# Will this change to a Trainium2 kernel pass its check?

The kernel runs 3 model parts in a row (sana, mpt1b, qwenmoe) on the 8 cores of one Trainium2 chip. It is written with Tile and Bass and kept as a source tree under src/, which a build step joins into one file. The check builds it, runs it in the instruction-level simulator with the race detector on, and compares the outputs with a reference. The source before the change passes.

## The change

~~~diff
--- a/src/common/project.py
+++ b/src/common/project.py
@@ -1,3 +1,4 @@
+from src.common.ticks import wait
 def project(pe, out, lhs, rhs, rows, more=(), meanwhile=(), soon=()):
     n = len(rows)
     for k, r in enumerate(rows):
@@ -17,4 +18,11 @@
     for j, (a, b) in enumerate(more):
         last = pe.matmul(out[0:32], a, b, start=False, stop=j == len(more) - 1)
     return last
+def warm_up(e, c, n):
+    pe = e.nc.tensor
+    bank = e.acc.take(pe)
+    wait(pe, (e.dve, c.made))
+    for _ in range(n):
+        last = pe.matmul(bank.f32[:, 0:128], c.ident[:], c.ones[:], start=True, stop=True)
+    bank.free = ((e.pe, e.pe.mark(last)),)
 
--- a/src/sana/order.py
+++ b/src/sana/order.py
@@ -1,3 +1,4 @@
+from src.common.project import warm_up
 from src.mpt1b import columns, prepare as mprep
 from src.sana import down, inputs, mix, oproj, prepare, qkv, state, up
 ORDER = (1, 2, 3, 0)
@@ -7,6 +8,7 @@
     head = lambda n, t, *calls: A.__setitem__((n, t), qkv.head_columns(e, c, p, n, t, T[t], calls))
     normed = lambda t: N.__setitem__(t, inputs.normed(e, c, p, t))
     ready = lambda t: T.__setitem__(t, inputs.turned(e, c, p, k.gains, t, N[t]))
+    warm_up(e, c, 64)
     normed(0), k.gains.turn(e, c), normed(1)
     ready(0), ready(1), normed(2), head("k", 0), head("k", 1)
     k.more.turn(e, c)
~~~

## Review

The change adds warm_up, which takes a PSUM bank, waits on c.made and issues 64 matmuls before the first normed call. The first question is what order.py of sana does around the inserted line and which objects e, c, p and k it holds.

~~~text
$ cat -n src/sana/order.py | sed -n '1,60p'
1	from src.mpt1b import columns, prepare as mprep
2	from src.sana import down, inputs, mix, oproj, prepare, qkv, state, up
3	ORDER = (1, 2, 3, 0)
4	def attention(k):
5	    e, c, p, m = k.e, k.c, k.p, k.m
6	    T, A, qT, N = {}, {}, {}, {}
7	    head = lambda n, t, *calls: A.__setitem__((n, t), qkv.head_columns(e, c, p, n, t, T[t], calls))
8	    normed = lambda t: N.__setitem__(t, inputs.normed(e, c, p, t))
9	    ready = lambda t: T.__setitem__(t, inputs.turned(e, c, p, k.gains, t, N[t]))
10	    normed(0), k.gains.turn(e, c), normed(1)
11	    ready(0), ready(1), normed(2), head("k", 0), head("k", 1)
12	    k.more.turn(e, c)
13	    G = prepare.make_G(e, p, k.more)
14	    ready(2), normed(3), head("k", 2), head("v", 0), head("v", 1, lambda: ready(3))
15	    mprep.load_up(e, m, k.ins, 0, 8, [(e.dve, N[3])])
16	    head("v", 2), head("k", 3), head("v", 3)
17	    here = {}
18	    divided = lambda t: N.__setitem__(t, state.divided(e, p, t, [A["q", t], ksum]))
19	    turned = lambda t: qT.__setitem__(t, state.queries(e, c, p, t, N[t]))
20	    mixed = lambda t: here.__setitem__(t, mix.mixed(e, p, t, [bd, qT[t]]))
21	    a, b, c4, d = ORDER
22	    head("q", a)
23	    bd, ksum = state.states(e, c, p, [A["k", 3], A["v", 3]])
24	    divided(a)
25	    head("q", b, lambda: turned(a))
26	    divided(b)
27	    head("q", c4, lambda: mixed(a), lambda: turned(b))
28	    divided(c4)
29	    head("q", d, lambda: mixed(b), lambda: turned(c4))
30	    divided(d)
31	    k.phase0 = [e.pe.at()]
32	    e.stream.wait(e.nc.tensor, "s_b_out")
33	    mixed(c4)
34	    k.gw = up.fold_up(e, p, [G])
35	    turned(d)
36	    mixed(d)
37	    return here
38	def tail(k, here):
39	    e, c, p, m = k.e, k.c, k.p, k.m
40	    e.stream.wait(e.nc.vector, "s_xo", "m_own")
41	    C, x2, M, H, hid, x = {}, {}, {}, {}, {}, {}
42	    send = lambda t: x2.__setitem__(t, oproj.send_residual(e, c, p, t, C[t]))
43	    for t, before in zip(ORDER, (None, *ORDER)):
44	        C[t] = oproj.residual(e, c, p, t, here[t], [] if before is None else [lambda: send(before)])
45	    send(ORDER[-1])
46	    k.alibi = mprep.alibi(e, m, k.phase0)
47	    M = {t: up.merged(e, c, p, t, x2[t]) for t in ORDER[:2]}
48	    sent = lambda t: hid.__setitem__(t, up.send_hidden(e, c, p, t, H[t]))
49	    for t, before in zip(ORDER, (None, *ORDER)):
50	        H[t] = up.hidden(e, c, p, t, x2[t], k.gw, M[t], [] if before is None else [lambda: sent(before)])
51	        if t == ORDER[1]:
52	            e.nc.scalar.preload_act_table_set(k.ROOTS)
53	            M |= {t: up.merged(e, c, p, t, x2[t]) for t in ORDER[2:]}
54	    Ga = mprep.make_G(e, m, k.more, "mpt1b_g_a", [])
55	    gone = lambda t: x.__setitem__(t, columns.send(e, c, m, t, m.xT[t], C[t]))
56	    for i, (t, before) in enumerate(zip(ORDER, (None, *ORDER))):
57	        y = down.output(e, c, p, t, hid[t], [lambda: sent(ORDER[-1])] if before is None else [lambda: gone(before - 1)])
58	        mprep.load_up(e, m, k.ins, 8 + 2 * i, 10 + 2 * i, [e.pe.at()])
59	        if t:
60	            C[t - 1] = columns.centred(e, m, t - 1, p.y0[:, t, 0:256], y)
~~~

What does project.py look like before the change, and which imports does it hold, since warm_up uses wait from src.common.ticks?

~~~text
$ cat -n src/common/project.py | sed -n '1,40p'
1	def project(pe, out, lhs, rhs, rows, more=(), meanwhile=(), soon=()):
2	    n = len(rows)
3	    for k, r in enumerate(rows):
4	        for call in {n - 12: soon, n - 6: meanwhile}.get(k, ()):
5	            call()
6	        last = pe.matmul(out, lhs(k)[0:r], rhs(k)[0:r], start=k == 0, stop=k == n - 1 and not more)
7	    pairs = more() if callable(more) else more
8	    for i, (a, b) in enumerate(pairs):
9	        last = pe.matmul(out, a, b, start=False, stop=i == len(pairs) - 1)
10	    return last
11	def column_sums(pe, out, G, rhs, rows, more=()):
12	    n = len(rows)
13	    for k, r in enumerate(rows):
14	        i = k % 4
15	        o = out[32 * i:32 * i + 32]
16	        last = pe.matmul(o, G[0:r, k, :], rhs(k)[0:r], start=k < 4, stop=k + 4 >= n and not (more and i == 0))
17	    for j, (a, b) in enumerate(more):
18	        last = pe.matmul(out[0:32], a, b, start=False, stop=j == len(more) - 1)
19	    return last
~~~

Where are the accumulator bank pool, c.made, c.ident and c.ones set and used over the whole of src?

~~~text
$ grep -rnE '\.made|\.ident|\.ones|\.acc\b|acc=' src
src/mpt1b/down.py:13:        bank = e.acc.take(pe)
src/mpt1b/down.py:29:    bank = e.acc.take(pe)
src/mpt1b/down.py:32:        last = pe.matmul(out, c.ident[:], m.got[t][:, r, :], start=r == 0, stop=r == 7)
src/mpt1b/mix.py:4:    bank = e.acc.take(pe)
src/mpt1b/up.py:14:        bank = e.acc.take(pe)
src/mpt1b/qkv.py:10:    bank = e.acc.take(pe)
src/mpt1b/qkv.py:22:    bank = e.acc.take(pe)
src/mpt1b/oproj.py:9:    bank = e.acc.take(nc.tensor)
src/qwenmoe/tokens.py:24:        last = nc.tensor.matmul(bank.f32[0:B, 0:1], q.sq[:, i, :], c.ones[:, 0:1], start=i == 0, stop=i == KT - 1)
src/qwenmoe/tokens.py:36:    qk, val = e.acc.take(pe), e.acc.take(pe)
src/qwenmoe/soften.py:16:        d = dve.mark(v.tensor_scalar(out=q.dg[:, h, :], in0=q.ident16, scalar1=q.pb[:, h, S:S + 1], scalar2=None, op0=ALU.mult))
src/qwenmoe/scores.py:24:            last = pe.transpose(bank.f32[0:B, P * i:P * i + P], q.st[:, j, h, :], c.identf[:])
src/qwenmoe/prepare.py:27:        last = pe.transpose(bank.bf16[:, P * i:P * i + P], blocks[:, i, :], c.ident[:])
src/qwenmoe/oproj.py:8:    bank = e.acc.take(pe)
src/qwenmoe/oproj.py:13:        last = pe.matmul(out[:, P * j:P * j + P], q.mine[:, j, :], c.ident[:], start=False, stop=j == 1, skip_group_check=True)
src/sana/down.py:9:    bank = e.acc.take(nc.tensor)
src/sana/inputs.py:25:            last = pe.transpose(bank.bf16[0:ROWS[k], P * (k - lo):P * (k - lo) + P], src, c.ident[:])
src/sana/inputs.py:28:        wait(eng, (e.pe, m), (e.dve, gains.made))
src/sana/state.py:11:        last = pe.matmul(total.f32[:, 0:HEADS], c.ones[:], p.kN[:, t, :], start=t == 0, stop=t == TILES - 1)
src/sana/state.py:20:    wait(v, (e.pe, e.pe.mark(last)), (e.dve, c.made))
src/sana/up.py:25:    bank = e.acc.take(nc.tensor)
src/sana/qkv.py:10:    bank = e.acc.take(nc.tensor)
src/sana/oproj.py:12:    bank = e.acc.take(nc.tensor)
src/sana/oproj.py:15:                   [(c.ones[0:1, :], p.b_out[:, 0, :])], meanwhile)
src/schedule.py:30:        self.q.ident16 = self.c.ident[0:16, 0:16]
src/common/turn.py:7:        last = e.nc.tensor.transpose(bank.bf16[0:n, 128 * i:128 * i + r], src, c.ident[0:r, 0:r])
src/common/norm.py:30:    turned = e.pe.mark(nc.tensor.transpose(bank.bf16[:, 0:128], md, c.ident[:]))
src/common/arena.py:16:        self.nc, self.placed, self.made = nc, [], []
src/common/arena.py:30:        self.made.append(self.nc.alloc_sbuf_tensor_at(name, list(shape), dtype, offset=self.base + lo))
src/common/arena.py:31:        return self.made[-1]
src/common/gains.py:19:        wait(pe, (e.dve, c.made))
src/common/gains.py:21:        pe.transpose(main.bf16[:, 0:n], rows[:], c.ident[0:n, 0:n])
src/common/gains.py:25:                last = pe.matmul(rest.f32[0:96, at:at + 1], ends[:, i, :].rearrange("o (p j) -> o p j", j=2)[:, :, j], c.ones[0:1, 0:1], start=True, stop=True)
src/common/gains.py:29:            self.made = e.dve.mark(v.tensor_copy(out[0:96, n:n + 2 * len(long)], rest.f32[0:96, 0:2 * len(long)]))
src/common/gains.py:30:        main.free = rest.free = ((e.dve, self.made),)
src/common/gains.py:35:        wait(engine, start, (e.dve, self.made))
src/common/consts.py:9:        self.identf = shelf.put("identf", [P, P], F32, 0, 6)
src/common/consts.py:10:        self.ident = shelf.put("ident", [P, P], BF, 0, 7)
src/common/consts.py:11:        self.ones = shelf.put("ones", [P, P], BF, 0, 6)
src/common/consts.py:14:        zero = pool.mark(nc.gpsimd.memset(self.identf[:], 0.0))
(47 lines in all)
~~~

The grep placed c.ident and c.ones in src/common/consts.py and showed 40 of 47 lines, so the place where c.made is set was not shown. Which engines write ident, ones and identf, and what does c.made mark?

~~~text
$ cat -n src/common/consts.py | sed -n '1,50p'
1	from concourse import mybir
2	from src.common.ticks import wait
3	BF, F32 = mybir.dt.bfloat16, mybir.dt.float32
4	ALU, ACT, AX = mybir.AluOpType, mybir.ActivationFunctionType, mybir.AxisListType.X
5	P = 128
6	class Consts:
7	    def __init__(self, e, shelf):
8	        nc, pool, dve = e.nc, e.pool, e.dve
9	        self.identf = shelf.put("identf", [P, P], F32, 0, 6)
10	        self.ident = shelf.put("ident", [P, P], BF, 0, 7)
11	        self.ones = shelf.put("ones", [P, P], BF, 0, 6)
12	        self.blocks = shelf.put("blocks", [P, P], F32, 0, 1)
13	        self.eps = shelf.put("eps", [P, 2], F32, 0, 6)
14	        zero = pool.mark(nc.gpsimd.memset(self.identf[:], 0.0))
15	        wait(nc.gpsimd, (pool, zero))
16	        self.ready = pool.mark(nc.gpsimd.affine_select(
17	            out=self.identf[:], in_=self.identf[:], compare_op=ALU.not_equal, fill=1.0, base=0, pattern=[[-1, P]], channel_multiplier=1))
18	        nc.vector.memset(self.ones[:], 1.0)
19	        nc.vector.memset(self.eps[:, 0:1], 1e-5)
20	        nc.vector.memset(self.eps[:, 1:2], 1e-6)
21	        nc.vector.memset(self.blocks[:], 0.0)
22	        wait(nc.vector, (pool, self.ready))
23	        self.made = dve.mark(nc.vector.tensor_copy(self.ident[:], self.identf[:]))
24	        wait(nc.vector, (dve, self.made))
25	        for i in range(4):
26	            s = slice(32 * i, 32 * i + 32)
27	            self.made = dve.mark(nc.vector.memset(self.blocks[s, s], 1.0))
~~~

The first results left open how wait and mark count and who takes banks. Where are the classes with take, mark, at and wait defined, and which lines use free?

~~~text
$ grep -rnE 'def (take|mark|at|wait|turn|put|prepare|peek|__init__)\b|\.free\b' src/common
src/common/turn.py:2:def turn(e, c, pieces, ready):
src/common/norm.py:33:    bank.free = ((e.dve, out),)
src/common/outputs.py:10:    def __init__(self, e, name, shape):
src/common/outputs.py:32:    def __init__(self, e, name):
src/common/arena.py:15:    def __init__(self, nc, es):
src/common/arena.py:33:    def __init__(self, arena, region, offset=0):
src/common/arena.py:35:    def put(self, name, shape, dtype, first, last):
src/common/gains.py:4:    def __init__(self, e, shelf, name, vectors, last):
src/common/gains.py:16:    def turn(self, e, c):
src/common/gains.py:30:        main.free = rest.free = ((e.dve, self.made),)
src/common/banks.py:4:    def __init__(self, nc, es, i):
src/common/banks.py:6:        self.free = ()
src/common/banks.py:14:    def __init__(self, banks):
src/common/banks.py:16:    def take(self, pe):
src/common/banks.py:19:        wait(pe, *bank.free)
src/common/stream.py:4:    def __init__(self, tc, engine, name, depth=DEPTH):
src/common/stream.py:14:    def __init__(self, tc):
src/common/stream.py:18:    def put(self, name, pairs, after=(), queue="sp", piece=512):
src/common/stream.py:26:    def wait(self, engine, *names):
src/common/consts.py:7:    def __init__(self, e, shelf):
src/common/env.py:7:    def __init__(self, tc, es):
src/common/exchange.py:3:    def __init__(self, tc, slots=4):
src/common/ticks.py:2:    def __init__(self, tc, name, fresh=False):
src/common/ticks.py:4:    def mark(self, inst, by=1):
src/common/ticks.py:8:    def at(self, n=None):
src/common/ticks.py:10:def wait(engine, *marks):
~~~

Consts lines 18 to 27 have ones and ident written on the vector engine, with made re-marked by the blocks memsets. How do mark and wait in ticks.py count?

~~~text
$ cat -n src/common/ticks.py | sed -n '1,30p'
1	class Tick:
2	    def __init__(self, tc, name, fresh=False):
3	        self.sem, self.n = tc.alloc_semaphore(name, fresh=fresh), 0
4	    def mark(self, inst, by=1):
5	        inst.then_inc(self.sem, by)
6	        self.n += by
7	        return self.n
8	    def at(self, n=None):
9	        return self, self.n if n is None else n
10	def wait(engine, *marks):
11	    for tick, n in marks:
12	        if n:
13	            engine.wait_ge(tick.sem, n)
~~~

The grep placed take at line 16 of src/common/banks.py, with a wait on bank.free at line 19. How does take rotate, and what do f32 and bf16 name?

~~~text
$ cat -n src/common/banks.py | sed -n '1,40p'
1	from src.common.consts import BF, F32
2	from src.common.ticks import wait
3	class Bank:
4	    def __init__(self, nc, es, i):
5	        self.t = es.enter_context(nc.psum_tensor(f"bank{i}", [128, 512], F32))
6	        self.free = ()
7	    @property
8	    def f32(self):
9	        return self.t[:]
10	    @property
11	    def bf16(self):
12	        return self.t[:].bitcast(BF)
13	class Ring:
14	    def __init__(self, banks):
15	        self.banks, self.i = list(banks), 0
16	    def take(self, pe):
17	        bank = self.banks[self.i % len(self.banks)]
18	        self.i += 1
19	        wait(pe, *bank.free)
20	        return bank
~~~

The grep in src/common also listed src/common/env.py. Which banks does it give to acc, and are any shared?

~~~text
$ cat -n src/common/env.py | sed -n '1,50p'
1	from src.common.arena import Arena
2	from src.common.banks import Bank, Ring
3	from src.common.exchange import Exchange
4	from src.common.stream import Stream
5	from src.common.ticks import Tick
6	class Env:
7	    def __init__(self, tc, es):
8	        self.tc, self.nc = tc, tc.nc
9	        self.pe, self.act, self.dve, self.pool = (Tick(tc, f"t_{x}") for x in ("pe", "act", "dve", "pool"))
10	        self.arena = Arena(self.nc, es)
11	        banks = self.banks = [Bank(self.nc, es, i) for i in range(8)]
12	        self.acc = Ring(banks[0:4])
13	        self.turns = Ring(banks[4:6])
14	        self.side = Ring(banks[6:8])
15	        self.wide = Ring(banks[4:8])
16	        self.others = []
17	        self.stream = Stream(tc)
18	        self.exchange = Exchange(tc)
19	    def memory(self, names):
20	        return [t[:] for t in (*self.arena.made, *(b.t for b in self.banks), *self.others) if t.name in names]
~~~

Env lines 11 to 15 give acc banks 0 to 3, and turns, side and wide banks 4 to 7, so one more take shifts the acc rotation by one. Hazards are a bank addressed by fixed number, a bank retaken before its free is set, and the wait on c.made and its marks. The lines of src/common/banks.py and src/common/env.py showed that take alone advances the index of a ring. Which lines touch the banks list or the acc ring other than by take, in the whole of src?

~~~text
$ grep -rnE 'banks|psum|acc\.[a-su-z]|skip_group_check|warm_up|e\.acc$|= e\.(acc|side|turns|wide)' src
src/mpt1b/down.py:13:        bank = e.acc.take(pe)
src/mpt1b/down.py:29:    bank = e.acc.take(pe)
src/mpt1b/mix.py:4:    bank = e.acc.take(pe)
src/mpt1b/up.py:14:        bank = e.acc.take(pe)
src/mpt1b/scores.py:9:    bank = e.side.take(nc.tensor)
src/mpt1b/prepare.py:58:        bank = e.side.take(nc.tensor)
src/mpt1b/qkv.py:10:    bank = e.acc.take(pe)
src/mpt1b/qkv.py:22:    bank = e.acc.take(pe)
src/mpt1b/oproj.py:9:    bank = e.acc.take(nc.tensor)
src/qwenmoe/tokens.py:21:    bank = e.side.take(nc.tensor)
src/qwenmoe/tokens.py:36:    qk, val = e.acc.take(pe), e.acc.take(pe)
src/qwenmoe/mix.py:6:    bank = e.side.take(pe)
src/qwenmoe/mix.py:10:        pe.matmul(mo[:, h, :], q.vn[:, h, :], q.dg[:, h, :], start=h == 0, stop=False, skip_group_check=True)
src/qwenmoe/mix.py:15:                                 stop=(h, b, j) == (1, B - 1, 1), skip_group_check=True)
src/qwenmoe/scores.py:7:    bank = e.side.take(pe)
src/qwenmoe/scores.py:19:    bank = e.side.take(pe)
src/qwenmoe/prepare.py:25:    bank = e.turns.take(pe)
src/qwenmoe/oproj.py:8:    bank = e.acc.take(pe)
src/qwenmoe/oproj.py:11:        pe.matmul(out, q.mixT[:, k, :], q.w_o[:, k, :], start=k == 0, stop=False, skip_group_check=True)
src/qwenmoe/oproj.py:13:        last = pe.matmul(out[:, P * j:P * j + P], q.mine[:, j, :], c.ident[:], start=False, stop=j == 1, skip_group_check=True)
src/sana/down.py:9:    bank = e.acc.take(nc.tensor)
src/sana/mix.py:7:    bank = e.side.take(pe)
src/sana/inputs.py:22:        bank = e.wide.take(pe)
src/sana/state.py:7:    bank, total = e.side.take(pe), e.side.take(pe)
src/sana/up.py:12:    bank = e.side.take(nc.tensor)
src/sana/up.py:25:    bank = e.acc.take(nc.tensor)
src/sana/qkv.py:10:    bank = e.acc.take(nc.tensor)
src/sana/oproj.py:12:    bank = e.acc.take(nc.tensor)
src/common/turn.py:3:    bank = e.turns.take(e.nc.tensor)
src/common/norm.py:28:    bank = e.turns.take(nc.tensor)
src/common/gains.py:20:        main, rest = e.turns.take(pe), e.side.take(pe)
src/common/banks.py:5:        self.t = es.enter_context(nc.psum_tensor(f"bank{i}", [128, 512], F32))
src/common/banks.py:14:    def __init__(self, banks):
src/common/banks.py:15:        self.banks, self.i = list(banks), 0
src/common/banks.py:17:        bank = self.banks[self.i % len(self.banks)]
src/common/env.py:2:from src.common.banks import Bank, Ring
src/common/env.py:11:        banks = self.banks = [Bank(self.nc, es, i) for i in range(8)]
src/common/env.py:12:        self.acc = Ring(banks[0:4])
src/common/env.py:13:        self.turns = Ring(banks[4:6])
src/common/env.py:14:        self.side = Ring(banks[6:8])
(42 lines in all)
~~~

The marks of ticks.py count at build time, so one extra t_pe mark moves later t_pe counts by one. The grep of takes placed sana qkv at line 10 with an acc take. What does each head in attention do between its take and its free?

~~~text
$ cat -n src/sana/qkv.py | sed -n '1,45p'
1	from src.common.consts import ACT
2	from src.common.project import project
3	from src.common.ticks import wait
4	from src.sana.config import BIASED, HEADS
5	def head_columns(e, c, p, m, t, ready, meanwhile=()):
6	    nc, h = e.nc, p.xt[4 + t]
7	    dst = {"q": p.qN, "k": p.kN, "v": p.vN}[m][:, t, :]
8	    e.stream.wait(nc.tensor, f"s_{m}")
9	    wait(nc.tensor, *ready)
10	    bank = e.acc.take(nc.tensor)
11	    out = bank.f32[:, 0:HEADS]
12	    last = project(nc.tensor, out, lambda k: h[:, k, :], lambda k: p.w[m][:, k, :], BIASED, (), meanwhile)
13	    done = e.pe.mark(last)
14	    if m == "v":
15	        wait(nc.vector, (e.pe, done))
16	        mark = e.dve, e.dve.mark(nc.vector.tensor_copy(dst, out))
17	    else:
18	        wait(nc.scalar, (e.pe, done))
19	        mark = e.act, e.act.mark(nc.scalar.activation(out=dst, in_=out, func=ACT.Relu))
20	    bank.free = (mark,)
21	    return mark
~~~

The lists showed takes as the path to acc in every printed line, but 40 of 42 lines were printed, and sana heads free their bank before the next acc take. The 64 new matmuls write the same 128 columns of bank 0 with start set and no reader between them, and the docs rule on matmul writes to PSUM is not shown yet. Which docs lines speak of write-after-write or of the race detector by name?

~~~text
$ grep -rnE 'race detector|WAW|write-after-write|race_detector|detect_race' docs
(library or docs, not printed)
~~~

The docs grep pointed to lines 189 and 206 of docs/trainium-docs/memories/02-psum.md. What do those lines say of one engine's own successive writes and of start on a region?

~~~text
$ cat -n docs/trainium-docs/memories/02-psum.md | sed -n '140,215p'
(library or docs, not printed)
~~~

By the PSUM page, TensorE's MATMULs begin and end in the order issued, and so do their PSUM writes, except that for different tiles it leaves the order of the writes open; the 64 warm-up matmuls share operands and output. What does the check say of the changed kernel?

## Verdict

1. The change puts 64 PE matmuls of ident and ones into acc bank 0, before normed(0), and adds one acc take and one t_pe mark.
2. Constants: consts.py lines 18 to 27 write ones and ident on vector before made; warm_up waits for made. That writer waits on pool (lines 14 to 22), not on PE, so those lines show no cycle. gains.py lines 19 to 25 already use ident and ones behind this wait.
3. Repeated writes: by the PSUM page, line 210, TensorE's MATMULs begin and end in the order issued, with the order of PSUM writes on different tiles left open; the 64 matmuls share operands and output. Each has start and stop, so no group stays open (line 169).
4. Rotation: env.py line 12 gives acc banks 0 to 3, and banks.py lines 16 to 20 rotate them. The printed acc takes go through this ring, so each later user moves by one bank while distances stay equal. Bank 0 returns at the fourth later take, behind the mark of the last warm-up matmul; qkv.py line 12 and project.py line 6 then begin with start.
5. Counts: ticks.py lines 4 to 9 compute marks at build time, so t_pe waits move with the marks.
6. The heaviest risk is the shifted rotation; some acc users were not opened, but the uniform shift likely leaves their order intact. The kernel likely passes.

Forecast: passes.

## The check

~~~text
tile_stack_sana_mpt1b_qwenmoe.py: 49 modules, 1539 lines
Relative error of output 0 in the simulator: 2.710e-03
Relative error of output 1 in the simulator: 4.012e-03
Relative error of output 2 in the simulator: 4.808e-03
1 passed
~~~

## What the pass rests on

The check passed with relative errors 2.710e-03, 4.012e-03 and 4.808e-03. The one guard on the operands of warm_up is its wait on c.made, because the consts.py memset and copy run on vector. Which lib lines name uninitialized reads, beside the race detector?

~~~text
$ grep -rnE 'uninitialized|uninitialised' lib/concourse
(library or docs, not printed)
~~~

The lib grep showed a setting check_uninitialized_reads, written with the default True in lib/concourse/timeline_sim.py line 176 and in bass_interp_rust.pyi; those lines did not show where a read raises. How does the check end when warm_up loses its wait on c.made?

The wait on c.made in warm_up is what holds PE back until vector has written ones (consts.py line 18) and ident (line 23). Without it nothing printed stands ahead of the 64 matmuls on PE in attention, and the first PE wait on c.made is the later one in gains.turn, line 19 of gains.py. The matmuls should read ident and ones while gpsimd and vector are still preparing them, so the simulator should stop on the read of unwritten bytes, or the race detector should report an unordered write by vector and read by PE.

~~~diff
--- a/src/common/project.py
+++ b/src/common/project.py
@@ -21,7 +21,6 @@
 def warm_up(e, c, n):
     pe = e.nc.tensor
     bank = e.acc.take(pe)
-    wait(pe, (e.dve, c.made))
     for _ in range(n):
         last = pe.matmul(bank.f32[:, 0:128], c.ident[:], c.ones[:], start=True, stop=True)
     bank.free = ((e.pe, e.pe.mark(last)),)
~~~

The check should fail early in the run, likely with an uninitialized read of ident or ones by a matmul in warm_up on several workers, or else with a RaceCondition on those tensors between PE and vector.

~~~text
tile_stack_sana_mpt1b_qwenmoe.py: 49 modules, 1538 lines
E   concourse.bass_interp.WorkerRaceCondition: Worker process crashed during simulation: 1 (exit code 1), 2 (exit code 1), 3 (exit code 1), 4 (exit code 1), 5 (exit code 1), 6 (exit code 1), 7 (exit code 1), 8 (exit code 1)
E   Worker 1 raised bass_rust.RaceCondition: Single-core race (core 0)
E   READ(timed_kernel/ones_99) without proper synchronization with prior op WRITE(timed_kernel/ones_99) which is DVE instruction #1, but this READ is only synchronized with DVE instructions through #0.
E   Prior Instruction I-107 : DVE Memset out=[dt.bfloat16@timed_kernel/ones_99_set:[[128, 128], [1, 128]]] mode=Const constant=16256  layer=timed_kernel
E   Current Instruction I-408 :  PE Matmult out=[dt.float32@bank0_set:[[512, 128], [1, 128]]] in=[dt.bfloat16@timed_kernel/ones_99_set:[[128, 128], [1, 128]], dt.bfloat16@timed_kernel/ident_98_set:[[128, 128], [1, 128]]] start_tensor_calc=True stop_tensor_calc=True tile_size=(128, 128) tile_position=(0, 0)  layer=timed_kernel
E   Prior WRITE AP: PhysicalAccessPattern(ap=[[128, 128], [1, 128]], offset=0, dtype=dt.bfloat16, dynamic_ap_info=None, memref='timed_kernel/ones_99', memsetref='timed_kernel/ones_99_set', shape_register=None, bass_ap=None)
E   Current READ AP: PhysicalAccessPattern(ap=[[128, 128], [1, 128]], offset=0, dtype=dt.bfloat16, dynamic_ap_info=None, memref='timed_kernel/ones_99', memsetref='timed_kernel/ones_99_set', shape_register=None, bass_ap=None)
E   Shadow view of prior WRITE:5
E   Shadow view of current READ:5
E   Prior Instruction Traceback:
E     File "test_sim_stack_sana_mpt1b_qwenmoe.py", line 1161, in test_tile_stack_sana_mpt1b_qwenmoe
E       _rtest()
E     File "test_sim_stack_sana_mpt1b_qwenmoe.py", line 867, in test_tile_stack_sana_mpt1b_qwenmoe
E       _ret = tile_stack_sana_mpt1b_qwenmoe_kernel(tc, ins, outs)
E     File "src/main.py:11, in tile_stack_sana_mpt1b_qwenmoe_kernel
E       schedule__run(tc, ins, outs)
E     File "src/schedule.py:89, in schedule__run
E       k.start()
E     File "src/schedule.py:26, in start
E       self.c = common_consts__Consts(e, self.shelf)
E     File "src/common/consts.py:18, in __init__
E       nc.vector.memset(self.ones[:], 1.0)
E   Current Instruction Traceback:
E     File "test_sim_stack_sana_mpt1b_qwenmoe.py", line 1161, in test_tile_stack_sana_mpt1b_qwenmoe
E       _rtest()
E     File "test_sim_stack_sana_mpt1b_qwenmoe.py", line 867, in test_tile_stack_sana_mpt1b_qwenmoe
E       _ret = tile_stack_sana_mpt1b_qwenmoe_kernel(tc, ins, outs)
E     File "src/main.py:11, in tile_stack_sana_mpt1b_qwenmoe_kernel
E       schedule__run(tc, ins, outs)
E     File "src/schedule.py:90, in schedule__run
E       k.first()
E     File "src/schedule.py:41, in first
E       self.x2 = mpt1b_order__attention(self, sana_order__tail(self, sana_order__attention(self)))
E     File "src/sana/order.py:11, in sana_order__attention
E       common_project__warm_up(e, c, 64)
E     File "src/common/project.py:25, in common_project__warm_up
E       last = pe.matmul(bank.f32[:, 0:128], c.ident[:], c.ones[:], start=True, stop=True)
E   caused by RuntimeError: in instruction I-408: OpDebugInfo(OpDebugInfoData { op_name: None, tensorizer_id: None, filename: Some("tile_stack_sana_mpt1b_qwenmoe.py"), lineno: Some(600), bass_funcname: Some("common_project__warm_up"), kernel_name: Some("test_tile_stack_sana_mpt1b_qwenmoe:timed_kernel"), 
E   (The other workers' errors are in this exception's `raised`, and on stderr.)
1 failed
~~~

## Why

In src/common/project.py, warm_up makes PE wait on the vector tick t_dve at the count c.made before its matmuls read ident and ones, which src/common/consts.py writes on vector at lines 23 and 18. With that wait the check passed. With it removed, worker 1 raised a RaceCondition: the PE matmul's read of ones was not ordered after the DVE memset at line 18. The runs do not isolate ident, the shifted acc rotation or the free mark of bank 0.

In these runs, matmuls reading ones ahead of the PE wait on c.made in gains.turn failed without a wait of their own, while PE reads of constants behind a wait on c.made held: in gains.turn before the change, and in warm_up as well in the version that passed.

Read before the verdict: src/sana/order.py:1-60, src/common/project.py:1-40, src/common/consts.py:1-50, src/common/ticks.py:1-30, src/common/banks.py:1-40, src/common/env.py:1-50, src/sana/qkv.py:1-45, docs/trainium-docs/memories/02-psum.md:140-215.
